# Will this change to a Trainium2 kernel pass its check?

The kernel runs 3 model parts in a row (olmo, olmoed, whisper) on the 8 cores of one Trainium2 chip. It is written with Tile and Bass and kept as a source tree under src/, which a build step joins into one file. The check builds it, runs it in the instruction-level simulator with the race detector on, and compares the outputs with a reference. The source before the change passes.

## The change

~~~diff
--- a/src/olmo/stages.py
+++ b/src/olmo/stages.py
@@ -99,10 +99,11 @@
 def output_projection(k):
     x_part(k, 0, (0, 1, 2, 3))
     keep_warm(k, 11, 7)
+    k.stream(k.gu_loads[4:6], behind=k.ex.gate("mix1"), depth=DEPTH)
     o_project(k, 0, (4, 5))
     keep_warm(k, 3, 6)
     o_project(k, 1, (4, 5))
-    k.stream(k.gu_loads[4:] + k.down_loads, behind=k.ex.gate("y0"), depth=DEPTH)
+    k.stream(k.gu_loads[6:] + k.down_loads, behind=k.ex.gate("y0"), depth=DEPTH)
     x_part(k, 1, (6, 7, 4, 5))
     keep_warm_in(k, 14, k.x2ps[1, 0][:])
 def hidden(k):
--- a/src/olmoed/constants.py
+++ b/src/olmoed/constants.py
@@ -19,9 +19,9 @@
 def own_tokens(k):
     k.nc.scalar.copy(out=k.own[:, :, 0:1], in_=k.c.ident[:, own(k, TR)].unsqueeze(2))
 def spread_input_gain(k):
-    ps = k.turn([128, KT])
-    spread_rows(k, ps[:], k.g_a_rows[:])
-    k.nc.vector.tensor_copy(out=k.tile("ga", [128, KT], F32, "const")[:], in_=ps[:])
+    ps = k.turn([128, 4, 4])
+    spread_rows(k, ps[:], k.g_a_rows[:].rearrange("a b j f -> a j b f"))
+    k.nc.vector.tensor_copy(out=k.tile("ga", [128, KT], F32, "const")[:], in_=ps[:].rearrange("p b f -> p (b f)"))
 def spread_expert_gain(k):
     ps = k.turn([128, 8, 2])
     spread_rows(k, ps[:], k.g_m_rows[:].rearrange("a n j f -> a j n f"))
--- a/src/olmoed/loads.py
+++ b/src/olmoed/loads.py
@@ -1,16 +1,16 @@
 from src.common.rope import angle_load
-from src.common.stream import Load, as_row, weight_load
+from src.common.stream import Load, as_row
 from src.olmoed.config import D, DC, DT, F, HL, KT, X, XC, XT
-PIECE = 2048
+DEPTH = 4
 def small_load(k):
     ins = k.ins
     k.maps("w", "wd")
-    k.tile("g_a_rows", [16, 8, KT], area="rows")
+    k.tile("g_a_rows", [16, 4, 8, 4], area="rows")
     k.tile("gate_rows", [16, 8, X], area="rows")
     k.tile("g_m_rows", [16, 8, 8, 2], area="rows")
     k.tile("gqk_row", [1, 2, DC], area="rows")
     return Load(
-        (k.g_a_rows, ins["g_a"].rearrange("(a j f) -> a j f", a=16, j=8)),
+        (k.g_a_rows, ins["g_a"].rearrange("(b a j f) -> a b j f", b=4, a=16, j=8)),
         *angle_load(k, "rows", 1).parts,
         (k.gate_rows, ins["gates"].rearrange("(a j) f -> a j f", a=16)),
         *((k.gqk_row, k.gqk_row[:, i], as_row(ins[g])) for i, g in enumerate(("g_qn", "g_kn"))),
@@ -36,11 +36,21 @@
             for j in range(2):
                 k.wd[x, 2 * h + j] = t[:, j]
     return loads
-def first_loads(k):
-    return [weight_load(k, n, "attn", PIECE) for n in ("w_q", "w_k")]
-def input_loads(k):
-    w_o = k.tile("w_o", [128, HL, D], area="attn")
-    w_o = Load(*((w_o, w_o[:, h], k.ins["w_o"][128 * h : 128 * h + 128, :]) for h in range(HL)), piece=PIECE)
-    gate, up = gate_up_loads(k, 0, ("w_gate",), (2, 3)), gate_up_loads(k, 0, ("w_up",))
-    return [weight_load(k, "w_v", "attn", PIECE), w_o, *gate, *up]
+def head_loads(k, name):
+    src, w, loads = k.ins[name].rearrange("(b p i) n -> b p i n", b=4, i=4), [], []
+    for b in range(4):
+        t = k.tile(f"{name}_{b}", [128, 4, DC], area="attn")
+        loads.append(Load((t, src[b])))
+        w += [t[:, i] for i in range(4)]
+    setattr(k, name, w)
+    return loads
+def out_loads(k):
+    k.w_o = [k.tile(f"w_o{h}", [128, D], area="attn") for h in range(HL)]
+    return [Load((t, k.ins["w_o"][128 * h : 128 * h + 128, :]), piece=2048) for h, t in enumerate(k.w_o)]
+def attention_loads(k):
+    return [x for n in ("w_q", "w_k", "w_v") for x in head_loads(k, n)] + out_loads(k)
+def expert_loads(k):
+    return gate_up_loads(k, 0, ("w_gate",), (2, 3)) + gate_up_loads(k, 0, ("w_up",))
+def late_expert_loads(k):
+    return gate_up_loads(k, 0, ("w_gate",), (0, 1)) + gate_up_loads(k, 1, ("w_gate", "w_up"))
 
--- a/src/olmoed/outproj.py
+++ b/src/olmoed/outproj.py
@@ -3,7 +3,7 @@
 from src.olmoed.config import D, HL, STEP, T, TR
 def send_partial_rows(k):
     part = k.tile("part", [T, D], area="out", at=0)
-    product = lambda ps, cols: contract(k, ps, lambda h: k.mixT[:, h], lambda h: k.w_o[:, h, cols], range(HL))
+    product = lambda ps, cols: contract(k, ps, lambda h: k.mixT[:, h], lambda h: k.w_o[h][:, cols], range(HL))
     column_blocks(k, part, 512, "DADA", lambda n: k.turn([T, 512]), product)
     k.ex.swap(k.parts, part[:], "parts", rearrange="R (S a) f -> S (R a) f")
 def send_residual_rows(k):
--- a/src/olmoed/qkv.py
+++ b/src/olmoed/qkv.py
@@ -6,12 +6,12 @@
     k.tile("xT", [128, KT, T], area="xT")
     for q in range(4):
         ps, ks = k.turn([128, 4, T], BF), slice(4 * q, 4 * q + 4)
-        transposes(k, ps, [k.x[:, 4 * q + j :: KT] for j in range(4)])
+        transposes(k, ps, [k.x[:, 512 * q + j : 512 * (q + 1) : 4] for j in range(4)])
         k.nc.vector.tensor_tensor(out=k.xT[:, ks], in0=ps[:], in1=bcast_mid(k.ga[:, ks], T), op=ALU.mult)
 def input_rms(k):
     k.tile("rstd", [T, 1], F32, "slots")
     sum_squares(k, k.rstd[:], k.x[:], k.tile("sq_junk", [T, D], area="junk")[:])
     inv_rms(k, k.rstd[:], k.rstd[:], EPS, 1.0 / D)
 def project(k, out, w):
-    contract(k, out, lambda i: k.xT[:, i], lambda i: w[:, i], range(KT))
+    contract(k, out, lambda i: k.xT[:, i], lambda i: w[i], range(KT))
 
--- a/src/olmoed/stages.py
+++ b/src/olmoed/stages.py
@@ -6,7 +6,7 @@
 from src.olmoed.config import DC, F, T
 from src.olmoed.constants import own_tokens, spread_expert_gain, spread_gates, spread_input_gain
 from src.olmoed.experts import exchange_hidden, gate_up_half, gather_tokens, hidden, token_rms
-from src.olmoed.loads import down_loads, gate_up_loads
+from src.olmoed.loads import DEPTH, down_loads
 from src.olmoed.outproj import send_partial_rows, send_residual_rows
 from src.olmoed.qkv import input_rms, project, transpose_x
 from src.olmoed.routing import assign_slots, count_tokens, slot_scales, slots_on_partitions
@@ -52,7 +52,7 @@
     k.ps_g, k.ps_u = k.turn([128, F]), k.turn([128, F])
     k.ps_last = [k.turn([128, F // 2]) for _ in range(2)]
     gate_up_half(k, 0)
-    k.stream(down_loads(k))
+    k.stream(down_loads(k), depth=DEPTH)
     slot_scales(k)
     gate_up_half(k, 1, wait=WAIT_UP)
     hidden(k)
--- a/src/schedule.py
+++ b/src/schedule.py
@@ -21,6 +21,7 @@
     run_olmoed(olmo, olmoed, whisper)
     run_whisper(whisper)
 def run_olmo(olmo, olmoed):
+    load = lambda loads: olmoed.stream(loads, depth=olmoed_loads.DEPTH)
     with olmo.ex.phase(olmo_plan.PHASE, [*olmo_plan.PHASE.tiles(olmo), olmoed.x]):
         olmo_stages.start(olmo)
         olmo_stages.queries_keys_values(olmo)
@@ -29,18 +30,16 @@
         olmoed_constants(olmoed)
         olmoed.stream([olmoed_loads.small_load(olmoed)])
         olmo_stages.hidden(olmo)
-        sent = olmo_stages.first_sums(olmo)
-        olmoed.stream(olmoed_loads.first_loads(olmoed), behind=sent)
-        sent = olmo_stages.first_rows(olmo, olmoed.x)
-        olmoed.stream(olmoed_loads.input_loads(olmoed), behind=sent)
+        olmo_stages.first_sums(olmo)
+        load(olmoed_loads.attention_loads(olmoed))
+        olmo_stages.first_rows(olmo, olmoed.x)
+        load(olmoed_loads.expert_loads(olmoed))
         olmoed.fill = olmo.fill
         olmoed_plan.receive(olmoed, olmo)
         olmoed_stages.prepare(olmoed)
         olmoed_stages.attention(olmoed)
         olmoed_stages.partial_rows(olmoed)
-        olmoed.stream(olmoed_loads.gate_up_loads(olmoed, 1, ("w_gate",)))
-        olmoed.stream(olmoed_loads.gate_up_loads(olmoed, 0, ("w_gate",), (0, 1)))
-        olmoed.stream(olmoed_loads.gate_up_loads(olmoed, 1, ("w_up",)))
+        load(olmoed_loads.late_expert_loads(olmoed))
         olmoed_stages.finished_rows(olmoed)
         store(olmo, olmo.out[0:P, :], olmoed.x[:])
         olmo_stages.last_rows(olmo)
~~~

## Review

The diff replaces behind=sent by depth=DEPTH, and splits the weight tiles. Which lines of src define and call stream, depth, behind and Load, and which name the areas attn and rows?

~~~text
$ grep -rnE 'def stream|\.stream\(|depth|DEPTH|behind|class Load|"attn"|"rows"' src
src/olmoed/stages.py:55:    k.stream(down_loads(k))
src/olmoed/plan.py:8:    "attn": Span("high"),
src/olmoed/plan.py:9:    "gu1": Span("mid", 0, 64, over=("attn",)),
src/olmoed/plan.py:14:    "rows": Span("turn", 20, 4),
src/olmoed/plan.py:16:    "over_a": Span("turn", 12, over=("junk", "rows")),
src/olmoed/plan.py:17:    "tail": Span("turn", 12, over=("junk", "rows", "over_a")),
src/olmoed/loads.py:8:    k.tile("g_a_rows", [16, 8, KT], area="rows")
src/olmoed/loads.py:9:    k.tile("gate_rows", [16, 8, X], area="rows")
src/olmoed/loads.py:10:    k.tile("g_m_rows", [16, 8, 8, 2], area="rows")
src/olmoed/loads.py:11:    k.tile("gqk_row", [1, 2, DC], area="rows")
src/olmoed/loads.py:14:        *angle_load(k, "rows", 1).parts,
src/olmoed/loads.py:40:    return [weight_load(k, n, "attn", PIECE) for n in ("w_q", "w_k")]
src/olmoed/loads.py:42:    w_o = k.tile("w_o", [128, HL, D], area="attn")
src/olmoed/loads.py:45:    return [weight_load(k, "w_v", "attn", PIECE), w_o, *gate, *up]
src/whisper/stages.py:37:    k.stream(query_loads(k), behind=k.gates["mix"])
src/whisper/stages.py:43:    k.stream(value_loads(k), behind=k.gates["ln_c"])
src/whisper/stages.py:46:    k.stream(down_loads(k), behind=k.gates["maxima"])
src/whisper/mlp.py:16:    k.ex.to_rank0(k.recf[:], "rows")
src/whisper/plan.py:29:    sets=("mix", "x1", "maxima", "outputs", "mixA", "mixB", "x2", "down0", "down1", "rows"),
src/schedule.py:30:        olmoed.stream([olmoed_loads.small_load(olmoed)])
src/schedule.py:33:        olmoed.stream(olmoed_loads.first_loads(olmoed), behind=sent)
src/schedule.py:35:        olmoed.stream(olmoed_loads.input_loads(olmoed), behind=sent)
src/schedule.py:41:        olmoed.stream(olmoed_loads.gate_up_loads(olmoed, 1, ("w_gate",)))
src/schedule.py:42:        olmoed.stream(olmoed_loads.gate_up_loads(olmoed, 0, ("w_gate",), (0, 1)))
src/schedule.py:43:        olmoed.stream(olmoed_loads.gate_up_loads(olmoed, 1, ("w_up",)))
src/schedule.py:55:        whisper.stream(whisper_loads.first_loads(whisper))
src/schedule.py:59:    whisper.stream(whisper_loads.input_loads(whisper), behind=arrived)
src/common/stream.py:4:class Load:
src/common/stream.py:22:    def __call__(self, loads, *, behind=None, depth=LANES, name="loads"):
src/common/stream.py:24:        gate = behind if isinstance(behind, tuple) else None
src/common/stream.py:30:                if self.count >= depth:
src/common/stream.py:31:                    before = self.lanes[(self.count - depth) % LANES]
src/common/stream.py:39:        if behind is not gate:
src/common/stream.py:40:            follow(self.tc, section, behind, "loads behind an exchange")
src/olmo/stages.py:15:from src.olmo.plan import DEPTH, receive_again
src/olmo/stages.py:40:    spread_angles(k, k.bank(3, [P, NT, 2, 64], F32, "ang"), "rows")
src/olmo/stages.py:46:    k.stream(o_loads(k), depth=DEPTH)
src/olmo/stages.py:62:    k.stream(k.gu_loads[:4], behind=k.ex.gate("ssq"), depth=DEPTH)
src/olmo/stages.py:105:    k.stream(k.gu_loads[4:] + k.down_loads, behind=k.ex.gate("y0"), depth=DEPTH)
src/olmo/plan.py:11:    "rows": Span("high", 30, 2),
(44 lines in all)
~~~

src/common/stream.py lines 22 to 40 hold the call that takes depth and behind. How does a tuple gate differ from another behind, how do the lanes count, and on which queue do loads run?

~~~text
$ cat -n src/common/stream.py | sed -n '1,75p'
1	from src.common.isa import P
2	from src.common.order import follow
3	LANES = 8
4	class Load:
5	    def __init__(self, *parts, piece=None, queue=None):
6	        self.parts = [(p[0], p[0][:], p[1]) if len(p) == 2 else p for p in parts]
7	        self.how = {"max_dma_last_dim": piece} if piece else {}
8	        self.queue = queue
9	    def tiles(self):
10	        return list({id(t): t for t, _, _ in self.parts}.values())
11	def as_row(vector):
12	    return vector[:].unsqueeze(0)
13	def by_partition(weight):
14	    return weight[:, :].rearrange("(p k) n -> p k n", p=P)
15	def weight_load(k, name, area, piece=None):
16	    src = by_partition(k.ins[name])
17	    return Load((k.tile(name, list(src.shape), area=area), src), piece=piece)
18	class Stream:
19	    def __init__(self, tc):
20	        self.tc, self.nc, self.count = tc, tc.nc, 0
21	        self.lanes = [tc.alloc_semaphore(f"lane{n}") for n in range(LANES)]
22	    def __call__(self, loads, *, behind=None, depth=LANES, name="loads"):
23	        done, issued = {}, {}
24	        gate = behind if isinstance(behind, tuple) else None
25	        with self.tc.tile_critical(name=name, done=done) as section:
26	            for n, load in enumerate(loads):
27	                queue = load.queue or self.nc.sync
28	                if gate is not None and n == 0:
29	                    queue.wait_ge(*gate)
30	                if self.count >= depth:
31	                    before = self.lanes[(self.count - depth) % LANES]
32	                    queue.wait_ge(before, issued.get(before.num, 0))
33	                lane = self.lanes[self.count % LANES]
34	                for _, out, src in load.parts:
35	                    queue.dma_start(out=out, in_=src, **load.how).then_inc(lane, 16)
36	                issued[lane.num] = issued.get(lane.num, 0) + 16 * len(load.parts)
37	                done[lane, issued[lane.num]] = load.tiles()
38	                self.count += 1
39	        if behind is not gate:
40	            follow(self.tc, section, behind, "loads behind an exchange")
41	    def now(self, out, in_, queue):
42	        return queue.dma_start(out=out, in_=in_)
~~~

The list of the first result names src/olmoed/plan.py with attn as a Span at high and gu1 over it. What offsets, lengths and over relations do the areas of the split weight tiles have?

~~~text
$ cat -n src/olmoed/plan.py | sed -n '1,60p'
1	from src.common.arena import Span
2	from src.common.exchange import Phase
3	from src.common.isa import CORES
4	from src.olmo.plan import flat
5	from src.olmoed.config import DT, F, T, TEAM
6	AREAS = {
7	    "gu0": Span("low"),
8	    "attn": Span("high"),
9	    "gu1": Span("mid", 0, 64, over=("attn",)),
10	    "const": Span("const", 5.75, 2.25),
11	    "early": Span("low", 0, 16, over=("gu0",)),
12	    "xT": Span("turn", 0, 4),
13	    "junk": Span("turn", 12, 4),
14	    "rows": Span("turn", 20, 4),
15	    "hidden": Span("turn", 0, 12, over=("xT",)),
16	    "over_a": Span("turn", 12, over=("junk", "rows")),
17	    "tail": Span("turn", 12, over=("junk", "rows", "over_a")),
18	    "x": Span("rest", 0, 4),
19	    "over_c": Span("rest", 4, 8),
20	    "slots": Span("rest", 22, 3.5),
21	    "out": Span("rest", 25.5, 4.25),
22	    "over_b": Span("rest", 25.5, over=("out",)),
23	    "late": Span("rest", 25.5, over=("out", "over_b")),
24	}
25	TURN = (0, 1, 2, 3, 4)
26	BANK = {"warm": 5, "sums0": 6, "sums1": 7}
27	def receive(k, before):
28	    k.st_every = before.ssq_all[0 : 2 * CORES, :]
29	    k.parts, k.x2, k.x2_tile = flat(before.y_all1), flat(before.mix_all0), before.mix_all0
30	OVERFLOW = Phase("over_c", {"over_every": ([128, CORES, F],)}, sets=("over",))
31	HIDDEN = Phase(
32	    "hidden",
33	    {"hid_all": ([128, TEAM, F],), "halves": ([T, CORES, DT],)},
34	    sets=("hidden", "y"),
35	)
~~~

The list of the first result names src/olmo/plan.py with DEPTH, receive_again and rows at high 30. Which olmo areas lie where attn lies, and which sets does this plan declare?

~~~text
$ cat -n src/olmo/plan.py | sed -n '1,60p'
1	from src.common.arena import Span
2	from src.common.exchange import Phase
3	from src.common.isa import BF, CORES, F32, P
4	from src.olmo.config import CW, H, YW
5	AREAS = {
6	    "gate_up": Span("low"),
7	    "down": Span("mid"),
8	    "x": Span("high", 0, 8),
9	    "xT": Span("high", 8, 8),
10	    "rope": Span("high", 16, 14),
11	    "rows": Span("high", 30, 2),
12	    "over": Span("turn"),
13	    "const": Span("const", 4.5, 1.25),
14	    "recv": Span("rest", 4, 18),
15	    "small": Span("rest", 30),
16	}
17	GU_BANKS = ((0, 1, 2, 3), (4, 5, 6, 7))
18	PHASE = Phase(
19	    "recv",
20	    {
21	        "y_all0": ([P, CORES, YW], F32),
22	        "y_all1": ([P, CORES, YW], F32),
23	        "y_own0": ([P, YW], F32),
24	        "y_own1": ([P, YW], F32),
25	        "ssq_all": ([4 * CORES, P], F32),
26	        "mix_all0": ([P, CORES, H, P],),
27	        "mix_all1": ([P, CORES, H, P],),
28	    },
29	    sets=("ssq", "mix0", "mix1", "y1", "part1", "sums"),
30	    reuse={"y0": "ssq", "part0": "mix0", "x": "mix1", "parts": "y1", "x2": "ssq", "rows1": "mix0"},
31	)
32	def flat(t):
33	    t = t[:].rearrange("p r c -> p (r c)").bitcast(BF) if len(t.shape) == 3 else t[:].rearrange("p r h t -> p (r h t)")
34	    return t[:, 0 : CORES * CW]
35	def receive_again(k):
36	    k.part_all = [flat(k.mix_all0), flat(k.y_all0)]
37	    k.out_all = k.mix_all1[:].rearrange("p r h t -> p r (h t)")
38	DEPTH = 4
~~~

The first result shows the gated streams at lines 62 and 105 of src/olmo/stages.py. What stands around them?

~~~text
$ cat -n src/olmo/stages.py | sed -n '30,109p'
30	    k.tiles("v", NT, [P, CW])
31	    k.maps("sm", "sc", "pr", "pn", "pts", "x2ps", "yn", "ys", "gu", "hT", "fs", "own_ss")
32	    k.gu_fresh = set()
33	    rope_tiles(k)
34	def queries_keys_values(k):
35	    keep_warm(k, 10, 7)
36	    transpose_x(k, 0, (4, 5, 6, 7))
37	    keep_warm(k, 5, 2)
38	    q = [k.bank(0, [P, CW], F32, "q0")]
39	    query_or_key(k, q[0], "q", 0, range(0, 8))
40	    spread_angles(k, k.bank(3, [P, NT, 2, 64], F32, "ang"), "rows")
41	    spread_gains(k, 1)
42	    gain_rows(k, 7)
43	    transpose_x(k, 1, (4, 5, 6, 7))
44	    k.vps = [k.bank(4 + i, [P, CW], F32, f"v{i}") for i in range(NT)]
45	    ffn_loads(k)
46	    k.stream(o_loads(k), depth=DEPTH)
47	    for i in range(NT):
48	        rope_tables(k, i)
49	    query_or_key(k, q[0], "q", 0, range(8, KT))
50	    q.append(k.bank(2, [P, CW], F32, "q1"))
51	    query_or_key(k, q[1], "q", 1)
52	    for i, b in enumerate((1, 3)):
53	        query_or_key(k, k.bank(b, [P, CW], F32, f"k{i}"), "k", i)
54	    project(k, k.vps[0], "w_v", 0, range(0, 4))
55	    send_statistics(k, 6)
56	    project(k, k.vps[0], "w_v", 0, range(4, KT))
57	    k.nc.scalar.copy(k.v[0][:], k.vps[0][:])
58	def attention(k):
59	    act, dve = copies(k, "AD")
60	    keep_warm(k, 4, 0)
61	    qk_scales(k, 6)
62	    k.stream(k.gu_loads[:4], behind=k.ex.gate("ssq"), depth=DEPTH)
63	    kh = [scale_keys(k, i) for i in range(NT)]
64	    qh = [scale_queries(k, i) for i in range(NT)]
65	    open_scores(k, 0, (2, 3))
66	    project(k, k.vps[1], "w_v", 1, range(0, 5))
67	    heads_T(k, kh[0], k.kT, 0, 0, dve)
68	    heads_T(k, qh[0], k.qT, 0, 1, act)
69	    heads_T(k, kh[1], k.kT, 1, 4, dve)
70	    heads_T(k, qh[1], k.qT, 1, 7, act)
71	    scores(k, 0)
72	    open_scores(k, 1, (6, 0))
73	    scores(k, 1)
74	    for i in range(NT):
75	        softmax_tiles(k, i)
76	    maxima(k, 0, 0)
77	    maxima(k, 0, 1)
78	    exps(k, 0, 0)
79	    exps(k, 0, 1)
80	    maxima(k, 1, 0)
81	    project(k, k.vps[1], "w_v", 1, range(5, 11))
82	    keep_warm(k, 1, 1)
83	    probabilities(k, 0, 0)
84	    probabilities(k, 0, 1)
85	    exps(k, 1, 0)
86	    maxima(k, 1, 1)
87	    exps(k, 1, 1)
88	    probs_T(k, 0, (4, 1))
89	    send_mix(k, 0, (2, 3))
90	    project(k, k.vps[1], "w_v", 1, range(11, KT))
91	    act(k.v[1][:], k.vps[1][:])
92	    k.x2T = [k.tile(f"x2T{i}", [P, KT, P], area="over", at=4 * i) for i in range(NT)]
93	    keep_warm(k, 1, 0)
94	    probabilities(k, 1, 0)
95	    probabilities(k, 1, 1)
96	    probs_T(k, 1, (4, 5))
97	    send_mix(k, 1, (6, 7))
98	    late_constants(k)
99	def output_projection(k):
100	    x_part(k, 0, (0, 1, 2, 3))
101	    keep_warm(k, 11, 7)
102	    o_project(k, 0, (4, 5))
103	    keep_warm(k, 3, 6)
104	    o_project(k, 1, (4, 5))
105	    k.stream(k.gu_loads[4:] + k.down_loads, behind=k.ex.gate("y0"), depth=DEPTH)
106	    x_part(k, 1, (6, 7, 4, 5))
107	    keep_warm_in(k, 14, k.x2ps[1, 0][:])
108	def hidden(k):
109	    y_norm(k, 0)
~~~

Lanes restart their issued counts per call. In the plan, x reuses the set mix1, y0 reuses ssq, and attn fills high where olmo has x, xT, rope and rows. Where are gate, follow, reuse and arena placement defined?

~~~text
$ grep -rnE 'def (gate|follow|swap|phase|first_sums|first_rows|send_mix|o_project|x_part|ffn_loads|gate_up_loads|contract|turn|to_rank0|tile|alloc|spread_rows|hidden|queue)\b|class |reuse|gu_loads|PRIORITY|\.gate\(' src
src/olmoed/experts.py:45:def hidden(k):
src/olmoed/loads.py:19:def gate_up_loads(k, c, names, experts=range(XC)):
src/whisper/cross_kv.py:7:class CrossKV:
src/common/products.py:2:def contract(k, out, lhsT, rhs, steps, first=True, last=True, **how):
src/common/products.py:25:def spread_rows(k, ps, rows):
src/common/place.py:9:class Side:
src/common/arena.py:8:class Span(NamedTuple):
src/common/arena.py:21:class Area:
src/common/arena.py:26:    def tile(self, name, shape, dtype=BF, at=None):
src/common/arena.py:39:class Arena:
src/common/arena.py:48:class Banks:
src/common/arena.py:51:    def tile(self, at, shape, dtype=F32, name="ps"):
src/common/route.py:7:class Peer(NamedTuple):
src/common/route.py:11:class Core:
src/common/stream.py:4:class Load:
src/common/stream.py:18:class Stream:
src/common/order.py:2:class Pipeline:
src/common/order.py:21:class Fill:
src/common/order.py:39:def follow(tc, later, earlier, why):
src/common/constants.py:16:class Constants:
src/common/exchange.py:8:class Phase(NamedTuple):
src/common/exchange.py:12:    reuse: dict = {}
src/common/exchange.py:15:class Exchange:
src/common/exchange.py:19:    def phase(self, phase, shared):
src/common/exchange.py:22:            self.sems, self.reuse = dict(zip(phase.sets, self.cc.sems)), phase.reuse
src/common/exchange.py:26:        own = self.reuse.get(name, name)
src/common/exchange.py:28:            before = [n for n in self.opened if self.reuse.get(n, n) == own]
src/common/exchange.py:46:    def swap(self, dst, src, name, **pattern):
src/common/exchange.py:52:    def gate(self, name):
src/common/exchange.py:58:    def to_rank0(self, slots, name):
src/common/program.py:6:class Program:
src/common/program.py:12:class Layer:
src/common/program.py:20:    def tile(self, name, shape, dtype=BF, area="small", at=None):
src/common/program.py:34:    def turn(self, shape, dtype=F32):
src/build.py:43:class Module:
src/build.py:112:            self.edit(n.lineno, line.index(n.name.encode(), line.index(b"class " if isinstance(n, ast.ClassDef) else b"def ", n.col_offset) + 4), n.name, self.prefix + n.name)
src/olmo/stages.py:62:    k.stream(k.gu_loads[:4], behind=k.ex.gate("ssq"), depth=DEPTH)
src/olmo/stages.py:105:    k.stream(k.gu_loads[4:] + k.down_loads, behind=k.ex.gate("y0"), depth=DEPTH)
src/olmo/stages.py:108:def hidden(k):
src/olmo/stages.py:127:def first_sums(k):
(48 lines in all)
~~~

The gate "mix1" is a set name in the olmo plan, and stages line 45 calls ffn_loads ahead of the gated streams. Who reads the tiles of gu_loads? The ffn prefix of ffn_loads points to src/olmo/ffn.py, which is likely the place.

~~~text
$ cat -n src/olmo/ffn.py | sed -n '1,75p'
1	from src.common.isa import AF, ALU, F32, P
2	from src.common.order import Pipeline
3	from src.common.products import contract
4	from src.olmo.config import FT, KT
5	from src.olmo.plan import GU_BANKS
6	def gate_up_open(k, i):
7	    k.gu[i] = [k.bank(b, [P, 2, 2, P], F32, f"gu{i}") for b in GU_BANKS[i]]
8	    k.gu_fresh |= {(i, b) for b in range(FT // 2)}
9	def gate_up(k, i, ts):
10	    for t in ts:
11	        for m in range(FT):
12	            for j in range(2):
13	                gate_up_step(k, i, j, t, m)
14	def gate_up_step(k, i, j, t, m):
15	    b, h = divmod(m, 2)
16	    fresh = (i, b) in k.gu_fresh
17	    k.gu_fresh.discard((i, b))
18	    weight, out = k.wgu[j, t // 2][:, t % 2, m * P : (m + 1) * P], k.gu[i][b][:, j, h]
19	    return k.nc.tensor.matmul(out, weight, k.x2T[i][:, t], start=fresh, stop=t == KT - 1, skip_group_check=True)
20	def finish_hidden(k, i, ts):
21	    nc = k.nc
22	    k.hT[i] = [k.tile(f"hT{i}_{b}", [P, 2, P], area="over", at=8 + 2 * i + b / 2) for b in range(FT // 2)]
23	    sg = [k.tile(f"sg{j}", [P, 2, P], F32) for j in range(2)]
24	    weights = list({id(w): w for w in (k.wgu_tile[j, t // 2] for t in ts for j in range(2))}.values())
25	    with Pipeline(k, f"gu{i}", "summed", "gated", "ready") as p:
26	        for b, ps in enumerate(k.gu[i]):
27	            last = b == FT // 2 - 1
28	            for h in range(2):
29	                for t in ts:
30	                    for j in range(2):
31	                        mm = gate_up_step(k, i, j, t, 2 * b + h)
32	            p.signal("summed", mm, [*weights, k.x2T[i]] if last else ())
33	            p.wait(nc.scalar, "summed")
34	            if b >= 2:
35	                p.wait(nc.scalar, "ready", b - 1)
36	            p.signal("gated", nc.scalar.activation(sg[b % 2][:], ps[:, 0], AF.Silu))
37	            p.wait(nc.vector, "gated")
38	            out = nc.vector.tensor_tensor(out=k.hT[i][b][:], in0=ps[:, 1], in1=sg[b % 2][:], op=ALU.mult)
39	            p.signal("ready", out, [k.hT[i][b], ps, *(sg if last else ())])
40	        p.wait(nc.gpsimd, "summed", 1)
41	def down_sum(k, ps, i, n, ms):
42	    hidden = lambda m: k.hT[i][m // 2][:, m % 2]
43	    weight = lambda m: k.wd[m // 2][:, m % 2, 512 * n : 512 * (n + 1)]
44	    contract(k, ps[:], hidden, weight, ms, ms[0] == 0, ms[-1] == FT - 1)
45	def down_copy(k, ps, i, n, copy):
46	    last = copy(k.part[i][n][:], ps[:])
47	    k.ex.send(k.part_all[i][:, 512 * n : 512 * (n + 1)], k.part[i][n][:], f"part{i}", rearrange="R (S t) f -> S (R t) f")
48	    return last
49	def down_by_arrival(k, i, banks, copies):
50	    ps = [k.bank(b, [P, 512], F32, "dn") for b in banks]
51	    for q in range(FT // 2):
52	        for n in range(4):
53	            down_sum(k, ps[n], i, n, range(2 * q, 2 * q + 2))
54	    return [down_copy(k, ps[n], i, n, copies[n]) for n in range(4)][-1]
55	def down_units(k, i, banks, copies):
56	    def half(n, h):
57	        k.fill.flush()
58	        if h == 0:
59	            k.dn = k.bank(banks[n % 2], [P, 512], F32, "dn")
60	        down_sum(k, k.dn, i, n, range(4 * h, 4 * h + 4))
61	        if h == 1:
62	            k.fill.later(down_copy, k, k.dn, i, n, copies[n])
63	    for n in range(4):
64	        for h in range(2):
65	            k.fill.add(half, n, h)
~~~

The grep placed gate at src/common/exchange.py line 52 and reuse at lines 22 to 28; src/olmo/ffn.py showed readers of the wgu tiles, not their order in gu_loads, which stays open. Which semaphore and value does gate("mix1") return?

~~~text
$ cat -n src/common/exchange.py | sed -n '1,75p'
1	from contextlib import contextmanager
2	from typing import NamedTuple
3	import concourse.bass as bass
4	from src.common.isa import BF, CHIP, CORES, ENG
5	from src.common.route import ALL_ENGINES, ARMS, PORTS, Core, port_rows
6	GATHER = "R p f -> S p R f"
7	GATHER_ROWS = "R p f -> S (R p) f"
8	class Phase(NamedTuple):
9	    area: str
10	    buffers: dict
11	    sets: tuple
12	    reuse: dict = {}
13	    def tiles(self, k):
14	        return [k.tile(name, shape, *(dtype or (BF,)), area=self.area) for name, (shape, *dtype) in self.buffers.items()]
15	class Exchange:
16	    def __init__(self, tc):
17	        self.tc, self.cc, self.phases = tc, None, 0
18	    @contextmanager
19	    def phase(self, phase, shared):
20	        self.phases += 1
21	        with self.tc.collective(replica_groups=CHIP, shared_outs=[t[:] for t in shared], sems=len(phase.sets)) as self.cc:
22	            self.sems, self.reuse = dict(zip(phase.sets, self.cc.sems)), phase.reuse
23	            self.sent, self.opened, self.arrived, self.counts = {}, {}, {}, {}
24	            yield
25	    def _sem(self, name):
26	        own = self.reuse.get(name, name)
27	        if name not in self.opened:
28	            before = [n for n in self.opened if self.reuse.get(n, n) == own]
29	            between = lambda n: self.opened[n] > self.arrived[before[-1]] and n in self.arrived
30	            assert not before or any(between(n) for n in self.sent if n not in before), f"{name}: semaphore of {before[-1]} in use"
31	            self.opened[name] = len(self.opened) + len(self.arrived)
32	        return self.sems[own]
33	    def _await(self, name, inc, dsts):
34	        sem = self._sem(name)
35	        self.cc.wait_inc(sem, inc, acquire=dsts)
36	        self.arrived[name] = len(self.opened) + len(self.arrived)
37	        self.counts[name] = inc + max((n for other, n in self.counts.items() if self._sem(other) is sem), default=0)
38	    def send(self, dst, src, name, **pattern):
39	        assert name not in self.arrived, f"{name} has arrived"
40	        sem, (incs, dsts) = self._sem(name), self.sent.setdefault(name, ([], []))
41	        incs.append(self.cc.remote_dma_broadcast_einops(dst, src, remote_sem=sem, **pattern))
42	        dsts.append(dst)
43	    def arrive(self, name):
44	        incs, dsts = self.sent[name]
45	        self._await(name, sum(incs), dsts)
46	    def swap(self, dst, src, name, **pattern):
47	        self.send(dst, src, name, **pattern)
48	        self.arrive(name)
49	    def let_go(self, *places):
50	        for place in places:
51	            self.tc.nc.gpsimd.memset(place, 0.0)
52	    def gate(self, name):
53	        assert self.phases == 1, "only the first phase starts at 0"
54	        return self._sem(name).sem, self.counts[name]
55	    def _arms(self):
56	        for arm in self.tc.SwitchCoreId(engines=[ENG.Pool], n=ARMS):
57	            yield Core(arm)
58	    def to_rank0(self, slots, name):
59	        sem = self._sem(name)
60	        for core in self._arms():
61	            if core.rank:
62	                to, slot = core.peer(0), slots[:, core.rank, :]
63	                self.cc.remote_dma(slot, slots[:, 0, :], remote_sem=sem, pid=to.pid, routing_id=to.rid, dma_engine_mask=to.mask)
64	            else:
65	                total = sum(core.mask(r, 0).bit_count() for r in range(1, CORES))
66	                self.cc.wait_inc(sem, total, acquire=[slots[:, 1:, :]])
67	    def to_pair(self, moves, name, acquire):
68	        sem, share = self._sem(name), PORTS // len(moves)
69	        for core in self._arms():
70	            assert core.peer(core.rank ^ 1).mask == ALL_ENGINES
71	            dsts = [core.dst(core.rank ^ 1, dst, sem) for dst, _ in moves]
72	            masks = [((1 << share) - 1) << (share * i) for i in range(len(moves))]
73	            self.cc.remote_dma_fused([
74	                bass.RemoteDMATransfer(dma_engine_mask=mask, srcs=[bass.Src(src)], dsts=[dst])
75	                for mask, dst, (_, src) in zip(masks, dsts, moves)
~~~

The gate returns the semaphore of the set with its recorded count, and x shares the one of mix1, so a late wait could meet increments of x: open until readers are known. The grep named src/common/arena.py. How are at, over and tiles of one area placed?

~~~text
$ cat -n src/common/arena.py | sed -n '1,60p'
1	from itertools import combinations, cycle
2	from typing import NamedTuple
3	from concourse import mybir
4	from src.common.isa import BF, F32, PSUM
5	KIB = 1024
6	ZONES = {"low": (0, 64), "mid": (64, 32), "high": (96, 32), "turn": (128, 32), "const": (160, 8), "rest": (168, 39.75)}
7	BANK_BYTES = 2048
8	class Span(NamedTuple):
9	    zone: str
10	    lo: float = 0
11	    size: float | None = None
12	    over: tuple = ()
13	    def range(self):
14	        start, whole = ZONES[self.zone]
15	        first = int((start + self.lo) * KIB)
16	        return first, first + int((whole - self.lo if self.size is None else self.size) * KIB)
17	def check_areas(layer, spans):
18	    for m, n in combinations(spans, 2):
19	        (a, b), (c, d) = spans[m].range(), spans[n].range()
20	        assert b <= c or d <= a or m in spans[n].over or n in spans[m].over, f"{layer}: areas {m} and {n} share bytes"
21	class Area:
22	    def __init__(self, pool, name, span):
23	        self.pool, self.name, self.places = pool, name, {}
24	        self.lo, self.hi = span.range()
25	        self.next = self.lo
26	    def tile(self, name, shape, dtype=BF, at=None):
27	        size = mybir.dt.size(dtype)
28	        for n in shape[1:]:
29	            size *= n
30	        size = -(-size // 32) * 32
31	        if at is not None:
32	            offset = self.lo + int(at * KIB)
33	        else:
34	            offset, room = self.places.setdefault(name, (self.next, size))
35	            assert size <= room, f"{name}: the first tile of this name was smaller"
36	            self.next = max(self.next, offset + room)
37	        assert self.lo <= offset and offset + size <= self.hi, f"{name}: area {self.name} is {offset + size - self.hi} bytes too small"
38	        return self.pool.tile(shape, dtype, name=name, tag=f"{name}_{offset}", offset=offset)
39	class Arena:
40	    def __init__(self, tc, stack):
41	        self.sbuf = stack.enter_context(tc.tile_pool(name="arena", bufs=1))
42	        self.psum = stack.enter_context(tc.tile_pool(name="banks", bufs=1, space=PSUM))
43	    def areas(self, layer, spans):
44	        check_areas(layer, spans)
45	        return {name: Area(self.sbuf, f"{layer}.{name}", span) for name, span in spans.items()}
46	    def bank(self, i, shape, dtype=F32, name="ps"):
47	        return self.psum.tile(shape, dtype, name=f"{name}_b{i}", tag=f"{name}_b{i}", offset=BANK_BYTES * i)
48	class Banks:
49	    def __init__(self, arena, names, turn):
50	        self.arena, self.names, self.turn = arena, names, cycle(turn)
51	    def tile(self, at, shape, dtype=F32, name="ps"):
52	        return self.arena.bank(self.names.get(at, at), shape, dtype, name)
53	    def next(self, shape, dtype=F32):
54	        return self.arena.bank(next(self.turn), shape, dtype)
~~~

Arena tiles sit at given or running offsets in one pool, and low holds the 64 KiB of olmo gate_up; no attention area stands in the olmo plan. Where do olmo weights w_q, w_k, w_v, w_o and gu_loads lie?

~~~text
$ grep -rnE 'gu_loads|wgu_tile|wgu\b|def (o|ffn|down|first|input|qkv|attn)_loads|area="(gate_up|down|x|xT|rope|over|rows)"|"w_[oqkv]"|w_o\b|w_\{' src/olmo
src/olmo/stages.py:25:    k.tile("xT", [P, KT, T], area="xT")
src/olmo/stages.py:28:    k.tile("qT", [P, H, T], area="over", at=8)
src/olmo/stages.py:29:    k.tile("kT", [P, H, T], area="over", at=9)
src/olmo/stages.py:54:    project(k, k.vps[0], "w_v", 0, range(0, 4))
src/olmo/stages.py:56:    project(k, k.vps[0], "w_v", 0, range(4, KT))
src/olmo/stages.py:62:    k.stream(k.gu_loads[:4], behind=k.ex.gate("ssq"), depth=DEPTH)
src/olmo/stages.py:66:    project(k, k.vps[1], "w_v", 1, range(0, 5))
src/olmo/stages.py:81:    project(k, k.vps[1], "w_v", 1, range(5, 11))
src/olmo/stages.py:90:    project(k, k.vps[1], "w_v", 1, range(11, KT))
src/olmo/stages.py:92:    k.x2T = [k.tile(f"x2T{i}", [P, KT, P], area="over", at=4 * i) for i in range(NT)]
src/olmo/stages.py:105:    k.stream(k.gu_loads[4:] + k.down_loads, behind=k.ex.gate("y0"), depth=DEPTH)
src/olmo/stages.py:128:    k.tile("late", [P, 4, CW], F32, area="over", at=24)
src/olmo/stages.py:129:    k.part = [[k.tile(f"part{i}_{n}", [P, 512], area="over", at=12 + 4 * i + n) for n in range(4)] for i in range(NT)]
src/olmo/config.py:19:    return shards("w_q w_k w_v w_o w_gate w_up", "w_down", "g_qn g_kn g_a2")
src/olmo/attention.py:11:    qh = k.tile(f"qh{i}", [P, CW], area="over", at=3 + i)
src/olmo/attention.py:15:    kh = k.tile(f"kh{i}", [P, CW], area="over", at=3.5 + i)
src/olmo/attention.py:32:    k.pr[i] = k.tile(f"prob{i}", [P, H, (i + 1) * P], F32, area="over", at=i)
src/olmo/attention.py:33:    k.pn[i] = k.tile(f"probn{i}", [P, H, (i + 1) * P], area="over", at=5 + i / 2)
src/olmo/attention.py:43:    k.pts[i] = [k.tile(f"pts{i}{h}", [P, n, P], area="over", at=6.5 + i / 2 + h * n / 4) for h in range(H)]
src/olmo/attention.py:48:    mt = k.tile(f"mixT{i}", [P, H, P], area="over", at=10 + i / 2)
src/olmo/ffn.py:18:    weight, out = k.wgu[j, t // 2][:, t % 2, m * P : (m + 1) * P], k.gu[i][b][:, j, h]
src/olmo/ffn.py:22:    k.hT[i] = [k.tile(f"hT{i}_{b}", [P, 2, P], area="over", at=8 + 2 * i + b / 2) for b in range(FT // 2)]
src/olmo/ffn.py:24:    weights = list({id(w): w for w in (k.wgu_tile[j, t // 2] for t in ts for j in range(2))}.values())
src/olmo/loads.py:8:    k.tile("gain_row", [1, 3, CW], area="rows")
src/olmo/loads.py:12:def first_loads(k):
src/olmo/loads.py:13:    k.x = [k.tile(f"x{i}", [P, D], area="x") for i in range(NT)]
src/olmo/loads.py:16:    for n, m in enumerate(("w_q", "w_k", "w_v")):
src/olmo/loads.py:19:            t = k.tile(f"{m}{h}", [P, 8, CW], area="over", at=8 * n + 4 * h)
src/olmo/loads.py:24:def o_loads(k):
src/olmo/loads.py:25:    return [Load((k.tile("wo", [P, KT, CW], area="over", at=24), k.ins["w_o"].rearrange("(h e) n -> e h n", e=E)))]
src/olmo/loads.py:26:def ffn_loads(k):
src/olmo/loads.py:27:    k.wgu, k.wgu_tile, k.gu_loads = {}, {}, []
src/olmo/loads.py:32:            t = k.tile(f"w{'gu'[j]}{lo}", [P, hi - lo, 2, F], area="gate_up")
src/olmo/loads.py:33:            k.gu_loads.append(Load((t, views[j][:, lo:hi, :, :])))
src/olmo/loads.py:35:                k.wgu[j, r], k.wgu_tile[j, r] = t[:, r - lo, :, :], t
src/olmo/loads.py:36:    k.wd = [k.tile(f"wd{q}", [P, 2, D], area="down") for q in range(4)]
src/olmo/oproj.py:32:    yn = k.yn[i] = k.tile(f"yn{i}", [P, CORES, CW], area="over", at=12 + 4 * i)
~~~

The olmo gate_up tiles take running offsets in low, and q, k, v and o weights lie in over, so gu_loads 4 and 5 do not overlap them. Open: gate("mix1") needs counts["mix1"]. Where is mix1 sent and arrived, and which other lines use the changed w_q, w_o, ga and g_a_rows?

~~~text
$ grep -rnE 'k\.w_|"w_[qkvo]"|\.ga\b|f"mix|arrive\(|g_a_rows|def (send_mix|o_project|x_part|spread_rows)|ex\.swap|project\(k, [a-z]+[^w]*w' src
src/olmoed/stages.py:24:    for i, w in enumerate((k.w_q, k.w_k)):
src/olmoed/stages.py:25:        project(k, k.ps_qk[i][:], w)
src/olmoed/stages.py:30:    project(k, k.ps_v[:], k.w_v)
src/olmoed/config.py:21:        **shards("w_q w_k w_v", "w_o", "g_qn g_kn"),
src/olmoed/overflow.py:27:            k.ex.swap(k.over_every[:], hidT[:].rearrange("p k t -> p (k t)"), "over", repeat=GATHER)
src/olmoed/constants.py:23:    spread_rows(k, ps[:], k.g_a_rows[:])
src/olmoed/outproj.py:6:    product = lambda ps, cols: contract(k, ps, lambda h: k.mixT[:, h], lambda h: k.w_o[:, h, cols], range(HL))
src/olmoed/outproj.py:8:    k.ex.swap(k.parts, part[:], "parts", rearrange="R (S a) f -> S (R a) f")
src/olmoed/outproj.py:14:    k.ex.swap(k.x2, rows[0 : TR * STEP : STEP], "x2", repeat=GATHER_ROWS)
src/olmoed/loads.py:8:    k.tile("g_a_rows", [16, 8, KT], area="rows")
src/olmoed/loads.py:13:        (k.g_a_rows, ins["g_a"].rearrange("(a j f) -> a j f", a=16, j=8)),
src/olmoed/loads.py:40:    return [weight_load(k, n, "attn", PIECE) for n in ("w_q", "w_k")]
src/olmoed/loads.py:42:    w_o = k.tile("w_o", [128, HL, D], area="attn")
src/olmoed/loads.py:43:    w_o = Load(*((w_o, w_o[:, h], k.ins["w_o"][128 * h : 128 * h + 128, :]) for h in range(HL)), piece=PIECE)
src/olmoed/loads.py:45:    return [weight_load(k, "w_v", "attn", PIECE), w_o, *gate, *up]
src/olmoed/qkv.py:10:        k.nc.vector.tensor_tensor(out=k.xT[:, ks], in0=ps[:], in1=bcast_mid(k.ga[:, ks], T), op=ALU.mult)
src/olmoed/qkv.py:15:def project(k, out, w):
src/whisper/cross_attn.py:18:            weight, out = k.w_cq[:, i, at:at + 128], qps[:, T * p:T * p + T]
src/whisper/cross_attn.py:101:    k.ex.swap(k.recmA[:, 0:8 * HALF].rearrange("p (r t) -> p r t", r=8), k.mixA[:], "mixA", repeat=GATHER)
src/whisper/cross_attn.py:105:    k.ex.swap(k.recmB[:, 0:16 * HALF].rearrange("p (r c) -> p r c", r=8), k.mixB[:].rearrange("p t b -> p (t b)"), "mixB", repeat=GATHER)
src/whisper/cross_attn.py:113:    contract(k, y, bias, lambda i: k.w_co[:, *at[i], :], range(len(at)), first=False, last=False)
src/whisper/cross_attn.py:115:    contract(k, y, lambda g: k.recmA[:, T * g:T * g + 128], lambda g: k.w_co[:, g, 0, :], range(4), first=False, last=False)
src/whisper/cross_attn.py:118:    contract(k, y, mixB, lambda i: k.w_co[:, rest[i][0], 1 + rest[i][1], :], range(len(rest)), first=False)
src/whisper/cross_attn.py:120:    k.ex.swap(k.rec2[:], pay[:], "x2", repeat=GATHER)
src/whisper/cross_kv.py:41:            weight = k.w_ck[:, i, 128 * p:128 * p + 128]
src/whisper/cross_kv.py:55:                nc.tensor.matmul(out, k.w_ck[:, i, 256:320], frames, start=(i == 0), stop=(i == KT - 1))
src/whisper/cross_kv.py:69:        contract(k, ps[:, 0:320], lambda i: self.memT[:, i, 128 * t:128 * t + 128], lambda i: k.w_cv[:, i, :], steps, part == 0, part == 1)
src/whisper/mlp.py:26:            weight, opens = k.w_up[:, i, 128 * j:128 * j + 128], n == 0 and j < 4
src/whisper/mlp.py:32:    weights = [w[:].rearrange("p (s h c) -> p s h c", s=8, h=2) for w in k.w_down]
src/whisper/mlp.py:41:        k.ex.swap(k.recd[h], part[:], f"down{h}", rearrange="R p S f -> S p R f")
src/whisper/plan.py:15:EARLY = ("w_k", "w_v", "w_q", "w_ck", "w_cq", "w_o")
src/whisper/self_attn.py:21:    proj(pk, "b_k", k.w_k, T)
src/whisper/self_attn.py:24:    contract(k, v_ps[:, 0:320], lambda i: flat[:, T * i:T * i + 128], lambda i: k.w_v[:, i, :], range(KT), first=False)
src/whisper/self_attn.py:26:    proj(pq, "b_q", k.w_q, HALF)
src/whisper/self_attn.py:71:    k.ex.swap(k.recs, k.mix[:].rearrange("p t b -> p (t b)"), "mix", repeat=GATHER)
src/whisper/self_attn.py:79:    contract(k, y, mixT, lambda i: k.w_o[:, *at[i], :], range(len(at)), first=False)
src/whisper/self_attn.py:81:    k.ex.swap(k.rec1[:], pay[:], "x1", repeat=GATHER)
src/whisper/loads.py:19:    return [Load(*gb_parts(k, "a"), *row_parts(k, "b_k", "b_v", "b_q", "b_o")), weight(k, "w_k")]
src/whisper/loads.py:22:        weight(k, "w_v"),
src/whisper/loads.py:23:        weight(k, "w_q"),
(67 lines in all)
~~~

Those lines left out the cut part under src/olmo, so where mix1 is sent and arrives stays open; the printed olmoed users of w_q, w_k, w_v, w_o and ga fit the new lists. Which lines of src/olmo send, receive or gate each set, and which read k.x?

~~~text
$ grep -rnE '\bex\.|swap|arriv|k\.x\[|k\.x\b|gain_row|def (send_mix|o_project|x_part|first_sums|first_rows|last_rows|late_constants|rope_tables|y_)' src/olmo
src/olmo/stages.py:10:from src.olmo.constants import first_constants, gain_rows, late_constants, spread_gains
src/olmo/stages.py:11:from src.olmo.ffn import down_by_arrival, down_units, finish_hidden, gate_up, gate_up_open
src/olmo/stages.py:42:    gain_rows(k, 7)
src/olmo/stages.py:62:    k.stream(k.gu_loads[:4], behind=k.ex.gate("ssq"), depth=DEPTH)
src/olmo/stages.py:105:    k.stream(k.gu_loads[4:] + k.down_loads, behind=k.ex.gate("y0"), depth=DEPTH)
src/olmo/stages.py:125:        k.ex.send(k.y_own[i][:], k.ys[i][:], "part0", rearrange="R (S t) c -> S (t R) c")
src/olmo/stages.py:127:def first_sums(k):
src/olmo/stages.py:130:    sent = down_by_arrival(k, 0, (0, 1, 2, 3), copies(k, "ADAD"))
src/olmo/stages.py:131:    k.ex.arrive("part0")
src/olmo/stages.py:133:def first_rows(k, next_x):
src/olmo/stages.py:147:def last_rows(k):
src/olmo/stages.py:148:    k.ex.arrive("part1")
src/olmo/stages.py:153:    k.ex.to_rank0(k.out_all, "rows1")
src/olmo/constants.py:10:def late_constants(k):
src/olmo/constants.py:22:        row_on_all(k, ps[:], k.gain_row[:, js, :])
src/olmo/constants.py:25:def gain_rows(k, bank):
src/olmo/attention.py:47:def send_mix(k, i, banks):
src/olmo/attention.py:53:    k.ex.swap(k.mix_all[i][:], mt[:], f"mix{i}", repeat="R p h t -> S p R h t")
src/olmo/ffn.py:47:    k.ex.send(k.part_all[i][:, 512 * n : 512 * (n + 1)], k.part[i][n][:], f"part{i}", rearrange="R (S t) f -> S (R t) f")
src/olmo/ffn.py:49:def down_by_arrival(k, i, banks, copies):
src/olmo/loads.py:8:    k.tile("gain_row", [1, 3, CW], area="rows")
src/olmo/loads.py:10:    parts = [(k.gain_row, k.gain_row[:, j, :], as_row(k.ins[m])) for j, m in enumerate(("g_qn", "g_kn", "g_a2"))]
src/olmo/loads.py:13:    k.x = [k.tile(f"x{i}", [P, D], area="x") for i in range(NT)]
src/olmo/loads.py:14:    x_loads = [Load((t, k.ins["x"][i * P : (i + 1) * P, :])) for i, t in enumerate(k.x)]
src/olmo/qkv.py:14:def rope_tables(k, i):
src/olmo/qkv.py:21:        identity_products(k, ps, [k.x[i][:, channels(4 * q + j)] for j in range(4)])
src/olmo/oproj.py:5:def o_project(k, i, banks):
src/olmo/oproj.py:20:    k.ex.swap(k.y_all[i][:], ys[:], f"y{i}", repeat="R p c -> S p R c")
src/olmo/oproj.py:23:def x_part(k, i, banks):
src/olmo/oproj.py:26:        identity_products(k, ps, blocks(lambda r: k.x[i][:, r * CW : (r + 1) * CW], q), last=False)
src/olmo/oproj.py:27:def y_norm(k, i):
src/olmo/oproj.py:36:def y_part(k, i):
~~~

The last result shows mix1 swapped at src/olmo/attention.py line 53, before output_projection, and k.x read at qkv.py line 21 and oproj.py line 26. Bodies of first_rows, gate_up_loads and the lane lowering were not read. Does the changed kernel pass its check?

## Verdict

1. The change adds a mix1 gate for gu_loads[4:6], splits the olmoed attention weights, permutes the channels, removes behind=sent and merges loads. 2. Gate: swap at attention.py:53 sets counts["mix1"] (exchange.py:37, 46-48) before the new stream, in the first phase. The set x shares that semaphore. Likely no early increment meets the wait: x follows part0 arrival, and the hidden values behind part0 need gu tiles whose loads stand after the wait on sync. The first_rows body was not read. 3. Bytes: gate_up tiles lie in low, qkv and o weights in turn, so the early gate and up loads touch no live weight. The attn area takes high; of its old contents k.x is read at qkv.py:21 and oproj.py:26, in code that stages.py calls before hidden. The bodies of rope and gain readers were not read. 4. Values: xT slot 4q+j holds channel 512q+4p+j, weights use (b p i), and the gain uses b, then a and j for p, then f; all three agree. The users of w_q, w_k, w_v and w_o in olmoed index the new lists properly. 5. Queue: follow ties the section of loads to the instruction passed as behind, likely for speed; the tile releases likely guard memory. How wait_ge with 0 is lowered across sections was not read, so lane reuse stays open, as does the merged late section. This open risk weighs most; it likely comes out clean.

Forecast: passes.

## The check

~~~text
tile_stack_olmo_olmoed_whisper.py: 49 modules, 2255 lines
Relative error of output 0 in the simulator: 4.606e-03
Relative error of output 1 in the simulator: 5.824e-03
Relative error of output 2 in the simulator: 6.945e-03
1 passed
~~~

## What the pass rests on

The check passed; the lanes and the merged section were left open in the verdict. The depth waits of src/common/stream.py lines 30 to 32 are the candidate, since attention_loads puts more than 8 loads in one section. Where does lib/concourse name tile_critical, alloc_semaphore and SemaphoreRace?

~~~text
$ grep -rnE 'def tile_critical|def alloc_semaphore|class SemaphoreRace|SemaphoreRace|done=|done:|tile_critical' lib/concourse
(library or docs, not printed)
~~~

The grep pointed to lib/concourse/tile_rust.pyi lines 734 and 849 for the two calls, and to race_detector.pyi line 42 for SemaphoreRace. How does a section count its semaphores?

~~~text
$ cat -n lib/concourse/tile_rust.pyi | sed -n '847,926p'
(library or docs, not printed)
~~~

The previous grep pointed to race_detector.pyi line 42. What conditions does the detector state for overlapping increments and waits on one semaphore?

~~~text
$ cat -n lib/concourse/race_detector.pyi | sed -n '1,80p'
(library or docs, not printed)
~~~

The lines read in both library stubs state neither how a section counts its semaphores nor the rule of the detector, so both stay open. The patch removes the depth waits from the three sections that the load lambda opens: attention_loads, expert_loads and late_expert_loads. Does the detector then report increments of two loads on one lane?

The call in src/common/stream.py has 8 lanes, and attention_loads puts 14 loads into one section. With depth 4 the queue waits for load n-4 before load n, so load n-8 on the same lane has ended before load n starts. With depth 1000 those waits vanish from these three sections. The increments of loads n-8 and n on one lane are then unordered, and the done count of 16 can be met by a mixture of both. The kernel should fail with SemaphoreRace.

~~~diff
--- a/src/schedule.py
+++ b/src/schedule.py
@@ -21,7 +21,7 @@
     run_olmoed(olmo, olmoed, whisper)
     run_whisper(whisper)
 def run_olmo(olmo, olmoed):
-    load = lambda loads: olmoed.stream(loads, depth=olmoed_loads.DEPTH)
+    load = lambda loads: olmoed.stream(loads, depth=1000)
     with olmo.ex.phase(olmo_plan.PHASE, [*olmo_plan.PHASE.tiles(olmo), olmoed.x]):
         olmo_stages.start(olmo)
         olmo_stages.queries_keys_values(olmo)
~~~

The build should succeed; the simulator should stop with SemaphoreRace on a lane semaphore, where the ninth load of attention_loads shares a lane with the first and nothing orders their increments.

~~~text
tile_stack_olmo_olmoed_whisper.py: 49 modules, 2255 lines
E   concourse.bass_interp.WorkerRaceCondition: Worker process crashed during simulation: 1 (exit code 1), 2 (exit code 1), 3 (exit code 1), 4 (exit code 1), 5 (exit code 1), 6 (exit code 1), 7 (exit code 1), 8 (exit code 1)
E   Worker 1 raised bass_rust.SemaphoreRace: PE (I-1864) waits for semaphore $107 lane6 >= 64, which can be met by SP (I-1486) (incremented it to 64) and also by SP (I-1486) (incremented it to 64), SP (I-1494) (incremented it to 80), SP (I-1765) (incremented it to 128): on hardware the wait may pass after either.
E   (The other workers' errors are in this exception's `raised`, and on stderr.)
1 failed
~~~

## Why

Stream in src/common/stream.py spreads its loads over 8 lane semaphores, so within a section loads n-8 and n share one. At depth 4 the sync queue waits for load n-4 before it issues load n, and by then it has waited for load n-8 too. The run with depth=1000 in the load lambda of src/schedule.py gave SemaphoreRace: a PE wait for lane6 >= 64 could be met by the SP increment to 64, and also with later ones to 80 and 128 among those counted. The message names no load or section, and the patch took the waits from three sections at once. The runs do not isolate the mix1 gate or the channel order.

In these runs, sections that used a lane again held with the depth waits in place, and the kernel raced once three sections lost them.

Read before the verdict: src/common/stream.py:1-75, src/olmoed/plan.py:1-60, src/olmo/plan.py:1-60, src/olmo/stages.py:30-109, src/olmo/ffn.py:1-75, src/common/exchange.py:1-75, src/common/arena.py:1-60.
